# Will this change to a Trainium2 kernel pass its check?

The kernel runs 3 model parts in a row (vitl, musicgen, llama1b) on the 8 cores of one Trainium2 chip. It is written with Tile and Bass and kept as a source tree under src/, which a build step joins into one file. The check builds it, runs it in the instruction-level simulator with the race detector on, and compares the outputs with a reference. The source before the change passes.

## The change

~~~diff
--- a/src/common/core.py
+++ b/src/common/core.py
@@ -12,22 +12,24 @@
         return self.n
 class Section:
     def __init__(self, core, name):
-        self.core, self.name, self.done, self.others = core, name, {}, []
+        self.core, self.name, self.done, self.last = core, name, {}, []
         turn = core.turn % SETS
         core.turn += 1
-        self.pe, self.act, self.dve, self.pool, self.sp = (Count(s) for s in core.sets[turn])
+        self.counts = self.pe, self.act, self.dve, self.pool, self.sp = [Count(s) for s in core.sets[turn]]
     def __enter__(self):
         self.guard = self.core.tc.tile_critical(name=self.name, done=self.done)
         self.guard.__enter__()
         return self
     def ends(self, count, *tensors):
         self.done.setdefault((count.sem, count.n), []).extend(t[:] for t in tensors)
+    def until(self, count, *tensors):
+        self.last.append((count, tensors))
     def rest(self, *tensors):
-        self.others += [t[:] for t in tensors]
+        self.last += [(count, tensors) for count in self.counts]
     def __exit__(self, *exc):
-        for count in (self.pe, self.act, self.dve, self.pool, self.sp):
+        for count, tensors in [*self.last, *((count, ()) for count in self.counts)]:
             if count.n:
-                self.done.setdefault((count.sem, count.n), []).extend(self.others)
+                self.done.setdefault((count.sem, count.n), []).extend(t[:] for t in tensors)
         return self.guard.__exit__(*exc)
 class Core:
     def __init__(self, tc, ins, outs):
--- a/src/common/flip.py
+++ b/src/common/flip.py
@@ -16,5 +16,8 @@
         else:
             nc.scalar.wait_ge(s.pe.sem, n)
             s.act(nc.scalar.activation(out=w.hT[:, :, tile(t)], in_=src, func=F.Copy))
+    s.until(s.pe, w.norm, w.hT, k.consts.ident)
+    s.ends(s.dve, k.banks.of(w.h, 0, 0))
+    s.ends(s.act, k.banks.of(w.h, 1, 0))
     return s.dve.n, s.act.n
 
--- a/src/common/fold.py
+++ b/src/common/fold.py
@@ -8,8 +8,8 @@
                 for m in range(w.shape[2] // 128):
                     group(k, s, bank[:, col : col + 1], [(w[:, j, 128 * m : 128 * m + 128], vec.bf16(bias)[:, j : j + 1]) for j in range(8)])
                     col += 1
-            s.rest(*weights, vec.raw)
-        s.rest(bank)
+            s.until(s.pe, *weights, vec.raw)
+        s.until(s.pe, bank)
 def biases(k, name, parts, bank):
     nc, bank, col = k.nc, k.banks[bank], 0
     with k.section(name) as s:
@@ -20,14 +20,14 @@
                 s.dve(nc.vector.tensor_copy(out=out[:], in_=src))
             else:
                 s.dve(nc.vector.tensor_tensor(out=out[:], in0=src, in1=more, op=A.add))
-                s.rest(*k.tensors_of(more))
+                s.until(s.dve, *k.tensors_of(more))
             s.ends(s.dve, out)
-        s.rest(bank)
+        s.until(s.dve, bank)
 def scale(k, name, weights, vec, gain):
     with k.section(name) as s:
         for w in weights:
             for j in range(8):
                 s.dve(k.nc.vector.tensor_scalar(out=w[:, j, :], in0=w[:, j, :], scalar1=vec[gain][:, j : j + 1], scalar2=None, op0=A.mult))
             s.ends(s.dve, w)
-        s.rest(vec.wide)
+        s.until(s.dve, vec.wide)
 
--- a/src/common/mix.py
+++ b/src/common/mix.py
@@ -21,6 +21,8 @@
     for t in (0, 1):
         nc.tensor.wait_ge(s.dve.sem, mixed[t])
         send_tile(k, s, w, t, [(w.mixT[:, tile(t)], wo[:])])
+    s.until(s.pe, *b.probs, *k.flipT, w.mixT, wo, k.consts.ident)
+    s.until(s.dve, *k.tensors_of(bias))
 def flip_rows(k, s, w, t, vs):
     nc, b = k.nc, w
     bank, n = b16(k.banks.of(w.h, t, 0)), vs[0][1]
@@ -45,6 +47,6 @@
     s.act(nc.scalar.activation(out=w.send[t][:, LEFT], in_=left[0:TILE, :], func=F.Copy))
     nc.vector.wait_ge(s.pe.sem, n)
     s.dve(nc.vector.tensor_copy(out=w.send[t][:, RIGHT], in_=right[0:TILE, :]))
-    s.ends(s.act, w.send[t])
-    s.ends(s.dve, w.send[t])
+    s.ends(s.act, w.send[t], left)
+    s.ends(s.dve, w.send[t], right)
 
--- a/src/common/mlp.py
+++ b/src/common/mlp.py
@@ -11,4 +11,5 @@
 def down_half(k, s, w, weight):
     for t in (0, 1):
         send_tile(k, s, w, t, [(w.hidT[:, m, tile(t)], weight[:, m, :]) for m in range(4)])
+    s.until(s.pe, w.hidT, weight)
 
--- a/src/common/owner.py
+++ b/src/common/owner.py
@@ -11,7 +11,7 @@
             nc.tensor.matmul(bank, lhsT=lhsT, rhs=rows[:, cols], start=i == 0, stop=False)
     if OWN_WARM[w.h]:
         warm(k, s, k.banks.of(w.h, 1, 0), OWN_WARM[w.h])
-        s.rest(k.banks.of(w.h, 1, 0))
+        s.until(s.pe, k.banks.of(w.h, 1, 0))
     for t in (0, 1):
         for bank, cols in zip(banks, LR):
             ins = nc.tensor.matmul(bank, lhsT=k.consts.sel[:, t, :], rhs=w.recv[t][:, cols], start=False, stop=t == 1)
@@ -57,7 +57,12 @@
             top_part(k, s, w, banks, lambda i: (pe.sem, n))
         else:
             own_norm(k, s, w, banks, eps, low)
-            s.rest(*w.moments.all(), k.consts.power)
-        s.rest(*w.recv, w.top, k.consts.sel, k.banks.of(w.h, 0, 0), k.banks.of(w.h, 0, 1))
-        s.rest(*([w.low] if low else []), *k.tensors_of(*(x for pair in residual for x in pair), but=[w.top, w.low] if low else [w.top]))
+            s.until(s.dve, *w.moments.all())
+            s.until(s.pool, *w.moments.all(), k.consts.power)
+            s.until(s.act, w.moments.rs)
+        for count in (s.act, s.dve):
+            s.until(count, k.banks.of(w.h, 0, 0), k.banks.of(w.h, 0, 1))
+        s.until(s.pe, *w.recv, k.consts.sel)
+        s.until(s.dve, *([w.low, w.top] if low else []))
+        s.until(s.pe, *k.tensors_of(*(x for pair in residual for x in pair), but=[w.top, w.low] if low else [w.top]))
 
--- a/src/common/softmax.py
+++ b/src/common/softmax.py
@@ -33,5 +33,9 @@
         for head in (0, 1):
             p = b.probs[t][:, head, 0 : width[t]]
             s.dve(nc.vector.tensor_scalar(out=p, in0=p, scalar1=b.inv[t][:, head : head + 1], scalar2=None, op0=A.mult))
-        s.ends(s.dve, b.probs[t])
+        s.ends(s.dve, b.probs[t], b.total[t], b.inv[t])
+    s.until(s.act, *b.peak, *k.banks.half(w.h))
+    s.until(s.pe, w.qT)
+    if causal:
+        s.until(s.pe, k.consts.ident, k.consts.mask)
 
--- a/src/common/vectors.py
+++ b/src/common/vectors.py
@@ -15,7 +15,7 @@
     def widen(self):
         with self.k.section(f"{self.layer}_widen") as s:
             s.dve(self.k.nc.vector.tensor_copy(out=self.wide[:], in_=self.raw[:]))
-            s.rest(self.raw, self.wide)
+            s.until(s.dve, self.raw, self.wide)
     def __getitem__(self, name):
         return self.wide[:, self.at[name]]
     def bf16(self, name):
@@ -44,7 +44,8 @@
             p = s.pe(ins)
             nc.vector.wait_ge(s.pe.sem, p)
             s.dve(nc.vector.tensor_copy(out=self.wide[:], in_=k.banks[bank][:, 0:n]))
-            s.rest(self.row, self.wide, k.consts.ones, k.banks[bank])
+            s.until(s.pe, self.row, k.consts.ones)
+            s.until(s.dve, self.wide, k.banks[bank])
     def __getitem__(self, name):
         at = self.at[name]
         return self.wide[:, at.start // 128 : at.stop // 128]
--- a/src/common/warm.py
+++ b/src/common/warm.py
@@ -2,7 +2,7 @@
 def warm(k, s, bank, n):
     zero = k.consts.zero
     if n:
-        s.rest(zero)
+        s.until(s.pe, zero)
     for _ in range(n):
         k.nc.tensor.matmul(bank[:, 0:512], lhsT=zero[:, 0:128], rhs=zero[:], start=True, stop=True)
 
--- a/src/common/work.py
+++ b/src/common/work.py
@@ -20,6 +20,4 @@
         self.top = place("own", f"top{h}", [OWN, 1024], BF16)
         self.low = place("own", f"low{h}", [OWN, 1024], BF16)
         self.moments = Moments(k, "const", f"m{h}")
-    def softmax_rows(self):
-        return *self.probs, *self.peak, *self.total, *self.inv
 
--- a/src/llama1b/down.py
+++ b/src/llama1b/down.py
@@ -17,7 +17,9 @@
             else:
                 nc.vector.wait_ge(s.pe.sem, n)
                 s.dve(nc.vector.tensor_copy(out=p.send[q][:, cols], in_=bank))
-        s.rest(p.rows, p.hidT, p.send[q], *p.down, k.consts.odd8, k.banks[2 * q], k.banks[2 * q + 1])
+        s.until(s.pe, p.rows, p.hidT, *p.down, k.consts.odd8)
+        s.until(s.act, p.send[q], k.banks[2 * q])
+        s.until(s.dve, p.send[q], k.banks[2 * q + 1])
 def own(k, p, q):
     nc = k.nc
     with k.section(f"llama_own{q}") as s:
@@ -30,5 +32,7 @@
             else:
                 nc.vector.wait_ge(s.pe.sem, n)
                 s.dve(nc.vector.tensor_copy(out=p.y[q][:, cols], in_=bank))
-        s.rest(p.recv[q], p.y[q], k.consts.sel12, k.banks[4 + 2 * q], k.banks[5 + 2 * q])
+        s.until(s.pe, p.recv[q], k.consts.sel12)
+        s.until(s.act, p.y[q], k.banks[4 + 2 * q])
+        s.until(s.dve, p.y[q], k.banks[5 + 2 * q])
 
--- a/src/llama1b/gate.py
+++ b/src/llama1b/gate.py
@@ -23,5 +23,7 @@
             n = s.pe(ins)
             nc.vector.wait_ge(s.pe.sem, n)
             s.dve(nc.vector.tensor_copy(out=p.hidT[:, 4 * h : 4 * h + 4, :].rearrange("p m t -> p (m t)"), in_=b[:, 0 : 4 * ROWS]))
-        s.rest(p.hT, p.act, p.hid, p.hidT, p.scale, *p.gate, *p.up, k.consts.ident, *k.banks.t[0:4])
+        s.until(s.pe, p.hT, p.hid, *p.gate, *p.up, k.consts.ident)
+        s.until(s.act, p.scale)
+        s.until(s.dve, p.act, p.hidT, p.scale, *k.banks.t[0:4])
 
--- a/src/llama1b/rows.py
+++ b/src/llama1b/rows.py
@@ -21,7 +21,9 @@
                         s.act(nc.scalar.activation(out=dst, in_=src, func=F.Identity, bias=0.0, scale=g))
         s.ends(s.dve, p.hT)
         s.ends(s.act, p.hT)
-        s.rest(p.rows, k.consts.odd, p.vec.wide, k.banks[0], k.banks[1])
+        s.until(s.pe, p.rows, k.consts.odd)
+        s.until(s.dve, p.vec.wide, k.banks[0])
+        s.until(s.act, p.vec.wide, k.banks[1])
 def scale(k, p):
     nc = k.nc
     with k.section("llama_scale") as s:
@@ -30,5 +32,6 @@
         n = s.dve(nc.vector.tensor_scalar(out=p.scale[:, 1:2], in0=p.scale[:, 0:1], scalar1=1.0 / WIDTH, scalar2=EPS, op0=A.mult, op1=A.add))
         nc.gpsimd.wait_ge(s.dve.sem, n)
         s.pool(nc.gpsimd.tensor_tensor(out=p.scale[:, 2:3], in0=p.scale[:, 1:2], in1=k.consts.power[0:ROWS, :], op=A.pow))
-        s.rest(k.consts.power, p.picked, p.act, p.scale)
+        s.until(s.act, p.picked, p.act)
+        s.until(s.pool, k.consts.power, p.scale)
 
--- a/src/musicgen/attn.py
+++ b/src/musicgen/attn.py
@@ -11,14 +11,16 @@
         hT = lambda j: w.hT[:, j, :]
         q_and_k(k, s, w, hT, p.wq, p.wk, p.bias[:, 0:1], p.bias[:, 1:2])
         values(k, s, w, hT, p.wv)
-        s.rest(w.norm, w.hT, w.qT, w.kT, w.v, p.wq, p.wk, p.wv, p.bias, k.consts.ident, *k.banks.half(h))
+        s.until(s.pe, p.wq, p.wk, p.wv)
+        s.until(s.dve, w.qT, w.kT, p.bias, k.banks.of(h, 0, 1))
+        s.until(s.act, w.v, k.banks.of(h, 1, 1))
     with k.section(f"mg_rows{h}") as s:
         before = [(k.half[0].kT, 192)] if h else []
         softmax_half(k, s, w, lambda t: before + [(w.kT, 96 * t + 96)], causal=True)
-        s.rest(w.qT, w.kT, *([k.half[0].kT] if h else []), *w.softmax_rows(), k.consts.ident, k.consts.mask, *k.banks.half(h))
+        s.until(s.pe, w.kT, *([k.half[0].kT] if h else []))
 def mix(k, p, h):
     w = k.half[h]
     with k.section(f"mg_mix{h}") as s:
         mix_half(k, s, w, lambda t: [(k.half[c // 2].v[:, c % 2, :], 96) for c in range(2 * h + t + 1)], p.wo, p.bias[:, 2:3])
-        s.rest(*w.probs, *k.flipT, *(k.half[i].v for i in range(h + 1)), w.mixT, p.wo, p.bias, k.consts.ident, *k.banks.half(h))
+        s.until(s.pe, *(k.half[i].v for i in range(h + 1)))
 
--- a/src/musicgen/cross.py
+++ b/src/musicgen/cross.py
@@ -12,10 +12,11 @@
         q_and_k(k, s, w, lambda j: w.hT[:, j, :], p.cq, None, p.cbias[:], None)
         nc.tensor.wait_ge(s.dve.sem, s.dve.n)
         softmax_half(k, s, w, lambda t: [(p.kT, SOURCE)])
-        s.rest(w.norm, w.hT, w.qT, p.cq, p.cbias, p.kT, *w.softmax_rows(), k.consts.ident, *k.banks.half(h))
+        s.until(s.pe, p.cq, p.kT)
+        s.until(s.dve, p.cbias)
 def mix(k, p, h):
     w = k.half[h]
     with k.section(f"mg_cross_mix{h}") as s:
         mix_half(k, s, w, lambda t: [(p.v, SOURCE)], p.co, p.zero[:])
-        s.rest(*w.probs, *k.flipT, p.v, w.mixT, p.co, p.zero, k.consts.ident, *k.banks.half(h))
+        s.until(s.pe, p.v)
 
--- a/src/musicgen/mlp.py
+++ b/src/musicgen/mlp.py
@@ -12,10 +12,10 @@
             s.act(nc.scalar.activation(out=w.hidT[:, m, :], in_=bank, func=F.Gelu_apprx_tanh, bias=p.ubias[:, m : m + 1], scale=1.0))
         up_half(k, s, w, p.up, act)
         s.ends(s.act, w.hidT)
-        s.rest(w.norm, w.hT, p.up, p.ubias, k.consts.ident, *k.banks.half(h))
+        s.until(s.pe, p.up)
+        s.until(s.act, p.ubias, k.banks.of(h, 0, 1), k.banks.of(h, 1, 1))
 def down(k, p, h):
     w = k.half[h]
     with k.section(f"mg_down{h}") as s:
         down_half(k, s, w, p.down)
-        s.rest(w.hidT, p.down, *k.banks.half(h))
 
--- a/src/vitl/attn.py
+++ b/src/vitl/attn.py
@@ -4,10 +4,10 @@
     w = k.half[h]
     with k.section(f"vitl_rows{h}") as s:
         softmax_half(k, s, w, lambda t: [(k.half[i].kT, 192) for i in (0, 1)])
-        s.rest(w.qT, *(k.half[i].kT for i in (0, 1)), *w.softmax_rows(), *k.banks.half(h))
+        s.until(s.pe, *(k.half[i].kT for i in (0, 1)))
 def mix(k, p, h):
     w = k.half[h]
     with k.section(f"vitl_mix{h}") as s:
         mix_half(k, s, w, lambda t: [(k.half[c // 2].v[:, c % 2, :], 96) for c in range(4)], p.wo, p.cols["bv"])
-        s.rest(*w.probs, *k.flipT, *(k.half[i].v for i in (0, 1)), w.mixT, p.wo, p.cols.wide, k.consts.ident, *k.banks.half(h))
+        s.until(s.pe, *(k.half[i].v for i in (0, 1)))
 
--- a/src/vitl/enter.py
+++ b/src/vitl/enter.py
@@ -27,8 +27,9 @@
             nc.scalar.wait_ge(s.pool.sem, b)
             s.act(nc.scalar.activation(out=p.n[c][:], in_=p.x[c][:], func=F.Identity, bias=m.rs[:, 1:2], scale=m.rs[:, 0:1]))
             s.ends(s.act, p.n[c])
-            s.rest(p.x[c], *m.all())
-        s.rest(k.consts.power)
+            s.until(s.act, p.x[c], m.rs)
+            s.until(s.pool, m.raw, m.mv)
+        s.until(s.pool, k.consts.power)
 def flip(k, p):
     nc = k.nc
     gain, bias = p.first["g_a"], p.first["b_a"]
@@ -48,7 +49,9 @@
             for j in range(DVE_TILES, 8):
                 at = 128 * (j - DVE_TILES)
                 s.act(nc.scalar.activation(out=p.hT[:, j, cols], in_=hi[:, at : at + 128], func=F.Identity, bias=bias[:, j : j + 1], scale=gain[:, j : j + 1]))
-        s.rest(*p.n, p.hT, p.first.wide, k.consts.ident, *k.banks.t[0:6])
+        s.until(s.pe, *p.n, k.consts.ident)
+        s.until(s.dve, p.hT, p.first.wide, *k.banks.t[0:6:2])
+        s.until(s.act, p.hT, p.first.wide, *k.banks.t[1:6:2])
 def heads(k, p, h):
     w = k.half[h]
     with k.section(f"vitl_heads{h}") as s:
@@ -57,5 +60,7 @@
             warm(k, s, k.banks.of(h, 0, 1), HEADS_WARM)
         q_and_k(k, s, w, hT, p.wq, p.wk, p.cols["bq"], p.cols["bk"])
         values(k, s, w, hT, p.wv)
-        s.rest(w.qT, w.kT, w.v, p.hT, p.wq, p.wk, p.wv, p.cols.wide, k.banks.of(h, 0, 1), k.banks.of(h, 1, 1))
+        s.until(s.pe, p.hT, p.wq, p.wk, p.wv)
+        s.until(s.dve, w.qT, w.kT, p.cols.wide, k.banks.of(h, 0, 1))
+        s.until(s.act, w.v, k.banks.of(h, 1, 1))
 
--- a/src/vitl/mlp.py
+++ b/src/vitl/mlp.py
@@ -8,7 +8,7 @@
 def prepare(k, p):
     with k.section("vitl_gate_bias") as s:
         s.dve(k.nc.vector.tensor_scalar(out=p.bgate[:], in0=p.bup[:], scalar1=GATE, scalar2=None, op0=A.mult))
-        s.rest(p.bup, p.bgate)
+        s.until(s.dve, p.bup, p.bgate)
     fold.scale(k, "vitl_scale", [p.up], p.vec, "g_m")
 def up(k, p, h):
     w, nc, freed = k.half[h], k.nc, {}
@@ -29,10 +29,11 @@
                     freed[i] = s.dve(nc.vector.scalar_tensor_tensor(out=w.hidT[:, i, :], in0=src, scalar=p.bup[:, i : i + 1], in1=p.gate[i % 2][:], op0=A.add, op1=A.mult))
         up_half(k, s, w, p.up, act)
         s.ends(s.dve, w.hidT)
-        s.rest(w.norm, w.hT, p.up, p.bgate, p.bup, *p.gate, k.consts.ident, *k.banks.half(h))
+        s.until(s.pe, p.up)
+        s.until(s.act, p.bgate)
+        s.until(s.dve, p.bup, *p.gate, k.banks.of(h, 0, 1), k.banks.of(h, 1, 1))
 def down(k, p, h):
     w = k.half[h]
     with k.section(f"vitl_down{h}") as s:
         down_half(k, s, w, p.down)
-        s.rest(w.hidT, p.down, *k.banks.half(h))
 
~~~

## Review

The change turns many calls of rest into until or ends, which list tensors under the counts of named engines; rest itself stays. How do Section, done and the semaphore sets in src/common/core.py work before the change?

~~~text
$ cat -n src/common/core.py | sed -n '1,80p'
1	from concourse import mybir
2	from src.common.arena import Arena
3	from src.common.banks import Banks
4	ENGINES = ("pe", "act", "dve", "pool", "sp")
5	SETS = 8
6	class Count:
7	    def __init__(self, sem):
8	        self.sem, self.n = sem, 0
9	    def __call__(self, ins, by=1):
10	        ins.then_inc(self.sem, by)
11	        self.n += by
12	        return self.n
13	class Section:
14	    def __init__(self, core, name):
15	        self.core, self.name, self.done, self.others = core, name, {}, []
16	        turn = core.turn % SETS
17	        core.turn += 1
18	        self.pe, self.act, self.dve, self.pool, self.sp = (Count(s) for s in core.sets[turn])
19	    def __enter__(self):
20	        self.guard = self.core.tc.tile_critical(name=self.name, done=self.done)
21	        self.guard.__enter__()
22	        return self
23	    def ends(self, count, *tensors):
24	        self.done.setdefault((count.sem, count.n), []).extend(t[:] for t in tensors)
25	    def rest(self, *tensors):
26	        self.others += [t[:] for t in tensors]
27	    def __exit__(self, *exc):
28	        for count in (self.pe, self.act, self.dve, self.pool, self.sp):
29	            if count.n:
30	                self.done.setdefault((count.sem, count.n), []).extend(self.others)
31	        return self.guard.__exit__(*exc)
32	class Core:
33	    def __init__(self, tc, ins, outs):
34	        self.tc, self.nc, self.ins, self.outs = tc, tc.nc, ins, outs
35	        self.arena, self.banks = Arena(tc.nc), Banks(tc.nc)
36	        self.sets = [[tc.alloc_semaphore(f"s{i}_{e}") for e in ENGINES] for i in range(SETS)]
37	        self.turn = 0
38	    def section(self, name):
39	        return Section(self, name)
40	    def tensors_of(self, *views, but=()):
41	        found = {v.tensor.name: v.tensor for v in (x[:] for x in views)}
42	        for t in but:
43	            found.pop(t[:].tensor.name, None)
44	        return list(found.values())
~~~

Lines 23 to 30 give each rest tensor the final count of every engine that incremented. Sections take semaphores from eight sets in turn, core.py line 16. In src/common/owner.py, which engine reads or writes recv, top, low and the moments?

~~~text
$ cat -n src/common/owner.py | sed -n '1,65p'
1	from src.common.norm import scales
2	from src.common.ops import A, F, LEFT, OWN, RIGHT
3	from src.common.warm import OWN as OWN_WARM
4	from src.common.warm import warm
5	LR = (LEFT, RIGHT)
6	def sum_rows(k, s, w, residual):
7	    nc = k.nc
8	    banks = [k.banks.of(w.h, 0, i)[0:OWN, :] for i in (0, 1)]
9	    for bank, cols in zip(banks, LR):
10	        for i, (lhsT, rows) in enumerate(residual):
11	            nc.tensor.matmul(bank, lhsT=lhsT, rhs=rows[:, cols], start=i == 0, stop=False)
12	    if OWN_WARM[w.h]:
13	        warm(k, s, k.banks.of(w.h, 1, 0), OWN_WARM[w.h])
14	        s.rest(k.banks.of(w.h, 1, 0))
15	    for t in (0, 1):
16	        for bank, cols in zip(banks, LR):
17	            ins = nc.tensor.matmul(bank, lhsT=k.consts.sel[:, t, :], rhs=w.recv[t][:, cols], start=False, stop=t == 1)
18	            if t == 1:
19	                s.pe(ins)
20	    return banks
21	def top_part(k, s, w, banks, done):
22	    nc = k.nc
23	    for i in (1, 0):
24	        nc.scalar.wait_ge(*done(i))
25	        a = s.act(nc.scalar.activation(out=w.top[:, LR[i]], in_=banks[i], func=F.Copy))
26	    s.ends(s.act, w.top)
27	    return a
28	def own_norm(k, s, w, banks, eps, low):
29	    nc, m = k.nc, w.moments
30	    nc.vector.wait_ge(s.pe.sem, s.pe.n)
31	    stat = s.dve(nc.vector.bn_stats(out=m.raw[0:OWN, 0, :], in_=banks[0]))
32	    pe, act, dve = s.pe, s.act, s.dve
33	    top = top_part(k, s, w, banks, lambda i: (pe.sem, pe.n) if i else (dve.sem, stat))
34	    nc.vector.wait_ge(act.sem, top - 1)
35	    s.dve(nc.vector.bn_stats(out=m.raw[0:OWN, 1, :], in_=banks[1]))
36	    r, b = scales(k, s, m, OWN, eps)
37	    if w.h:
38	        nc.scalar.wait_ge(s.pool.sem, b)
39	        s.act(nc.scalar.activation(out=w.yn[:, LEFT], in_=banks[0], func=F.Identity, bias=m.rs[0:OWN, 1:2], scale=m.rs[0:OWN, 0:1]))
40	    else:
41	        nc.vector.wait_ge(s.pool.sem, r)
42	        nc.vector.wait_ge(act.sem, top)
43	        s.dve(nc.vector.tensor_scalar(out=w.yn[:, LEFT], in0=banks[0], scalar1=m.mv[0:OWN, 0:1], scalar2=m.rs[0:OWN, 0:1], op0=A.subtract, op1=A.mult))
44	        s.ends(s.dve, w.yn)
45	        nc.scalar.wait_ge(s.pool.sem, b)
46	    a = s.act(nc.scalar.activation(out=w.yn[:, RIGHT], in_=banks[1], func=F.Identity, bias=m.rs[0:OWN, 1:2], scale=m.rs[0:OWN, 0:1]))
47	    s.ends(s.act, w.yn)
48	    if low:
49	        nc.vector.wait_ge(act.sem, a)
50	        s.dve(nc.vector.tensor_tensor(out=w.low[:, LEFT], in0=banks[0], in1=w.top[:, LEFT], op=A.subtract))
51	        s.dve(nc.vector.tensor_tensor(out=w.low[:, RIGHT], in0=banks[1], in1=w.top[:, RIGHT], op=A.subtract))
52	def own(k, name, w, residual, eps=None, low=False):
53	    with k.section(name) as s:
54	        banks = sum_rows(k, s, w, residual)
55	        if eps is None:
56	            pe, n = s.pe, s.pe.n
57	            top_part(k, s, w, banks, lambda i: (pe.sem, n))
58	        else:
59	            own_norm(k, s, w, banks, eps, low)
60	            s.rest(*w.moments.all(), k.consts.power)
61	        s.rest(*w.recv, w.top, k.consts.sel, k.banks.of(w.h, 0, 0), k.banks.of(w.h, 0, 1))
62	        s.rest(*([w.low] if low else []), *k.tensors_of(*(x for pair in residual for x in pair), but=[w.top, w.low] if low else [w.top]))
~~~

The change adds lists to src/common/mix.py. Which engine makes the last access to probs, mixT, wo, the banks and send?

~~~text
$ cat -n src/common/mix.py | sed -n '1,55p'
1	from src.common.banks import b16
2	from src.common.ops import A, F, LEFT, RIGHT, TILE, tile
3	from src.common.warm import MIX, warm
4	def mix_half(k, s, w, values, wo, bias):
5	    nc, b = k.nc, w
6	    flipped, mixed = {}, {}
7	    for t in (0, 1):
8	        flipped[t] = flip_rows(k, s, w, t, values(t))
9	    warm(k, s, k.banks.of(w.h, 0, 1), MIX[w.h])
10	    for t in (0, 1):
11	        nc.tensor.wait_ge(*flipped[t])
12	        bank, vs = k.banks.of(w.h, t, 1), values(t)
13	        for head in (0, 1):
14	            r = slice(64 * head, 64 * head + 64)
15	            for i, (v, n) in enumerate(vs):
16	                col = (head * len(vs) + i) * TILE
17	                ins = nc.tensor.matmul(bank[r, 0:TILE], lhsT=v[0:n, r], rhs=k.flipT[t][0:n, col : col + TILE], start=i == 0, stop=i == len(vs) - 1)
18	        m = s.pe(ins)
19	        nc.vector.wait_ge(s.pe.sem, m)
20	        mixed[t] = s.dve(nc.vector.tensor_scalar(out=w.mixT[:, tile(t)], in0=bank[:, 0:TILE], scalar1=bias, scalar2=None, op0=A.add))
21	    for t in (0, 1):
22	        nc.tensor.wait_ge(s.dve.sem, mixed[t])
23	        send_tile(k, s, w, t, [(w.mixT[:, tile(t)], wo[:])])
24	def flip_rows(k, s, w, t, vs):
25	    nc, b = k.nc, w
26	    bank, n = b16(k.banks.of(w.h, t, 0)), vs[0][1]
27	    for head in (0, 1):
28	        for i in range(len(vs)):
29	            col = (head * len(vs) + i) * TILE
30	            ins = nc.tensor.transpose(bank[0:n, col : col + TILE], b.probs[t][:, head, n * i : n * i + n], k.consts.ident[0:TILE, 0:TILE])
31	    p, cols = s.pe(ins), 2 * len(vs) * TILE
32	    if t == 0:
33	        nc.scalar.wait_ge(s.pe.sem, p)
34	        return s.act.sem, s.act(nc.scalar.activation(out=k.flipT[t][0:n, 0:cols], in_=bank[0:n, 0:cols], func=F.Copy))
35	    nc.vector.wait_ge(s.pe.sem, p)
36	    return s.dve.sem, s.dve(nc.vector.tensor_copy(out=k.flipT[t][0:n, 0:cols], in_=bank[0:n, 0:cols]))
37	def send_tile(k, s, w, t, pairs):
38	    nc = k.nc
39	    left, right = k.banks.of(w.h, t, 0), k.banks.of(w.h, t, 1)
40	    for bank, cols in ((left, LEFT), (right, RIGHT)):
41	        for i, (lhsT, rhs) in enumerate(pairs):
42	            ins = nc.tensor.matmul(bank[0:TILE, :], lhsT=lhsT, rhs=rhs[:, cols], start=i == 0, stop=i == len(pairs) - 1)
43	        n = s.pe(ins)
44	    nc.scalar.wait_ge(s.pe.sem, n - 1)
45	    s.act(nc.scalar.activation(out=w.send[t][:, LEFT], in_=left[0:TILE, :], func=F.Copy))
46	    nc.vector.wait_ge(s.pe.sem, n)
47	    s.dve(nc.vector.tensor_copy(out=w.send[t][:, RIGHT], in_=right[0:TILE, :]))
48	    s.ends(s.act, w.send[t])
49	    s.ends(s.dve, w.send[t])
~~~

src/common/softmax.py holds the softmax that the change annotates with peak under act and total and inv under dve. Which engine reads and writes each of those and the banks?

~~~text
$ cat -n src/common/softmax.py | sed -n '1,45p'
1	from src.common.ops import A, F, TILE, X, tile
2	def scores(k, s, w, t, keys, causal):
3	    nc = k.nc
4	    for head in (0, 1):
5	        bank, r, at = k.banks.of(w.h, t, head), slice(64 * head, 64 * head + 64), 0
6	        for kT, n in keys:
7	            last = at + n == sum(n for _, n in keys)
8	            ins = nc.tensor.matmul(bank[0:TILE, at : at + n], lhsT=w.qT[r, tile(t)], rhs=kT[r, 0:n], start=at == 0, stop=last and not causal)
9	            at += n
10	        if causal:
11	            ins = nc.tensor.matmul(bank[0:TILE, at - TILE : at], lhsT=k.consts.ident[0:TILE, 0:TILE], rhs=k.consts.mask[:], start=False, stop=True)
12	        s.pe(ins)
13	    return at
14	def softmax_half(k, s, w, keys, causal=False):
15	    nc, b = k.nc, w
16	    width, peak, exp = {}, {}, {}
17	    for t in (0, 1):
18	        width[t] = scores(k, s, w, t, keys(t), causal)
19	        scored = s.pe.n
20	        for head in (0, 1):
21	            nc.vector.wait_ge(s.pe.sem, scored - 1 + head)
22	            peak[t, head] = s.dve(nc.vector.tensor_reduce(out=b.peak[t][:, head : head + 1], in_=k.banks.of(w.h, t, head)[0:TILE, 0 : width[t]],
23	                                                          axis=X, op=A.max, negate=True))
24	    for t in (0, 1):
25	        for head in (0, 1):
26	            nc.scalar.wait_ge(s.dve.sem, peak[t, head])
27	            exp[t] = s.act(nc.scalar.activation(out=b.probs[t][:, head, 0 : width[t]], in_=k.banks.of(w.h, t, head)[0:TILE, 0 : width[t]], func=F.Exp,
28	                                                bias=b.peak[t][:, head : head + 1], scale=1.0, accum_out=b.total[t][:, head : head + 1]))
29	    for t in (0, 1):
30	        nc.vector.wait_ge(s.act.sem, exp[t])
31	        r = s.dve(nc.vector.reciprocal(out=b.inv[t][:], in_=b.total[t][:]))
32	        nc.vector.wait_ge(s.dve.sem, r)
33	        for head in (0, 1):
34	            p = b.probs[t][:, head, 0 : width[t]]
35	            s.dve(nc.vector.tensor_scalar(out=p, in0=p, scalar1=b.inv[t][:, head : head + 1], scalar2=None, op0=A.mult))
36	        s.ends(s.dve, b.probs[t])
~~~

Which pages in docs explain done?

~~~text
$ grep -rnE 'done=|tile_critical|`done`' docs
(library or docs, not printed)
~~~

Which engine touches which bank in flip.py?

~~~text
$ grep -rnE 'k\.banks|nc\.(scalar|vector|gpsimd|tensor|sync)\.[a-z_]+\(|^def ' src/common/flip.py
4:def flip_half(k, s, w):
6:    warm(k, s, k.banks.of(w.h, 0, 0), FLIP[w.h])
8:        bank = b16(k.banks.of(w.h, t, 0))
10:            ins = nc.tensor.transpose(bank[:, TILE * j : TILE * j + TILE], w.norm[:, t, j::8], k.consts.ident[0:TILE, 0:TILE])
14:            nc.vector.wait_ge(s.pe.sem, n)
15:            s.dve(nc.vector.tensor_copy(out=w.hT[:, :, tile(t)], in_=src))
17:            nc.scalar.wait_ge(s.pe.sem, n)
18:            s.act(nc.scalar.activation(out=w.hT[:, :, tile(t)], in_=src, func=F.Copy))
~~~

flip.py lines 6 to 18 show the transposes on banks.of(h, t, 0), copied out by DVE for t 0 and act for t 1. The docs search pointed to 02-tile.md lines 118 to 160. What does the page say that a value of done stands for?

~~~text
$ cat -n docs/trainium-docs/programming-models/02-tile.md | sed -n '116,176p'
(library or docs, not printed)
~~~

The up sections call up_half of src/common/mlp.py after the flip. Which banks does it use, and does it touch any bank after the flip?

~~~text
$ cat -n src/common/mlp.py | sed -n '1,15p'
1	from src.common.mix import send_tile
2	from src.common.ops import group, tile
3	def up_half(k, s, w, weight, act):
4	    for pair in (0, 1):
5	        bank = k.banks.of(w.h, pair, 1)
6	        for i in (0, 1):
7	            m = 2 * pair + i
8	            group(k, s, bank[:, 192 * i : 192 * i + 192], [(weight[:, j, 128 * m : 128 * m + 128], w.hT[:, j, :]) for j in range(8)])
9	        for i in (0, 1):
10	            act(s, w, 2 * pair + i, bank[:, 192 * i : 192 * i + 192])
11	def down_half(k, s, w, weight):
12	    for t in (0, 1):
13	        send_tile(k, s, w, t, [(w.hidT[:, m, tile(t)], weight[:, m, :]) for m in range(4)])
~~~

norm.py holds Moments and scales. Which engine touches raw, mv and rs last there?

~~~text
$ cat -n src/common/norm.py | sed -n '1,25p'
1	from src.common.ops import A, F32
2	class Moments:
3	    def __init__(self, k, region, name):
4	        self.raw = k.arena.place(region, f"{name}_raw", [128, 2, 6], F32)
5	        self.mv = k.arena.place(region, f"{name}_mv", [128, 2], F32)
6	        self.rs = k.arena.place(region, f"{name}_rs", [128, 2], F32)
7	    def all(self):
8	        return self.raw, self.mv, self.rs
9	def scales(k, s, m, rows, eps):
10	    nc = k.nc
11	    nc.vector.wait_ge(s.dve.sem, s.dve.n)
12	    n = s.dve(nc.vector.bn_aggr(out=m.mv[0:rows, :], in_=m.raw[0:rows, :, :].rearrange("p a b -> p (a b)")))
13	    nc.vector.wait_ge(s.dve.sem, n)
14	    n = s.dve(nc.vector.tensor_scalar(out=m.mv[0:rows, 1:2], in0=m.mv[0:rows, 1:2], scalar1=eps, scalar2=None, op0=A.add))
15	    nc.gpsimd.wait_ge(s.dve.sem, n)
16	    r = s.pool(nc.gpsimd.tensor_tensor(out=m.rs[0:rows, 0:1], in0=m.mv[0:rows, 1:2], in1=k.consts.power[0:rows, :], op=A.pow))
17	    nc.gpsimd.wait_ge(s.pool.sem, r)
18	    b = s.pool(nc.gpsimd.tensor_scalar(out=m.rs[0:rows, 1:2], in0=m.mv[0:rows, 0:1], scalar1=m.rs[0:rows, 0:1],
19	                                       scalar2=-1.0, op0=A.mult, op1=A.mult))
20	    return r, b
~~~

In src/vitl/enter.py the change lists x and rs under act, raw and mv under pool. Who reads and writes them, and the banks 0 to 5?

~~~text
$ cat -n src/vitl/enter.py | sed -n '1,62p'
1	from src.common.banks import b16
2	from src.common.norm import scales
3	from src.common.ops import A, F
4	from src.common.warm import warm
5	from src.common.project import q_and_k, values
6	from src.vitl.config import EPS
7	HEADS_WARM = 0
8	WARM = (0, 0, 0)
9	DVE_TILES = 5
10	def load(k, p):
11	    for c in range(3):
12	        k.nc.sync.dma_start(out=p.x[c][:], in_=p.ins["x"][128 * c : 128 * c + 128, :])
13	def load_own(k, p):
14	    nc = k.nc
15	    pid = nc.gpsimd.partition_id()
16	    for c in range(4):
17	        rows = p.ins["x"][96 * c : 96 * c + 96, :]
18	        nc.gpsimd.dma_start(out=p.xown[c // 2][12 * (c % 2) : 12 * (c % 2) + 12, :], in_=rows[k.ds(pid * 12, 12), :])
19	def norm(k, p):
20	    nc = k.nc
21	    with k.section("vitl_norm") as s:
22	        for c in range(3):
23	            m = p.moments[c]
24	            for i in (0, 1):
25	                s.dve(nc.vector.bn_stats(out=m.raw[:, i, :], in_=p.x[c][:, 512 * i : 512 * i + 512]))
26	            _, b = scales(k, s, m, 128, EPS)
27	            nc.scalar.wait_ge(s.pool.sem, b)
28	            s.act(nc.scalar.activation(out=p.n[c][:], in_=p.x[c][:], func=F.Identity, bias=m.rs[:, 1:2], scale=m.rs[:, 0:1]))
29	            s.ends(s.act, p.n[c])
30	            s.rest(p.x[c], *m.all())
31	        s.rest(k.consts.power)
32	def flip(k, p):
33	    nc = k.nc
34	    gain, bias = p.first["g_a"], p.first["b_a"]
35	    with k.section("vitl_flip") as s:
36	        for c in range(3):
37	            cols = slice(128 * c, 128 * c + 128)
38	            warm(k, s, k.banks[2 * c], WARM[c])
39	            lo, hi = (b16(k.banks[2 * c + i]) for i in (0, 1))
40	            for j in range(8):
41	                bank, at = (lo, j) if j < DVE_TILES else (hi, j - DVE_TILES)
42	                n = s.pe(nc.tensor.transpose(bank[:, 128 * at : 128 * at + 128], p.n[c][:, j::8], k.consts.ident[:]))
43	            nc.vector.wait_ge(s.pe.sem, n - 8 + DVE_TILES)
44	            for j in range(DVE_TILES):
45	                s.dve(nc.vector.tensor_scalar(out=p.hT[:, j, cols], in0=lo[:, 128 * j : 128 * j + 128], scalar1=gain[:, j : j + 1],
46	                                              scalar2=bias[:, j : j + 1], op0=A.mult, op1=A.add))
47	            nc.scalar.wait_ge(s.pe.sem, n)
48	            for j in range(DVE_TILES, 8):
49	                at = 128 * (j - DVE_TILES)
50	                s.act(nc.scalar.activation(out=p.hT[:, j, cols], in_=hi[:, at : at + 128], func=F.Identity, bias=bias[:, j : j + 1], scale=gain[:, j : j + 1]))
51	        s.rest(*p.n, p.hT, p.first.wide, k.consts.ident, *k.banks.t[0:6])
52	def heads(k, p, h):
53	    w = k.half[h]
54	    with k.section(f"vitl_heads{h}") as s:
55	        hT = lambda j: p.hT[:, j, 192 * h : 192 * h + 192]
56	        if h == 0:
57	            warm(k, s, k.banks.of(h, 0, 1), HEADS_WARM)
58	        q_and_k(k, s, w, hT, p.wq, p.wk, p.cols["bq"], p.cols["bk"])
59	        values(k, s, w, hT, p.wv)
60	        s.rest(w.qT, w.kT, w.v, p.hT, p.wq, p.wk, p.wv, p.cols.wide, k.banks.of(h, 0, 1), k.banks.of(h, 1, 1))
~~~

By 02-tile.md, a tile listed at several values counts as finished only once each of those values is reached. norm.py and enter.py order dve, pool, then act. In gate.py, does DVE really make the last access to act, scale, hidT and banks 0 to 3?

~~~text
$ cat -n src/llama1b/gate.py | sed -n '1,30p'
1	from src.common.banks import b16
2	from src.common.ops import A, F, LEFT, RIGHT
3	from src.llama1b.config import ROWS
4	def gate(k, p):
5	    nc = k.nc
6	    r = p.scale[:, 2:3]
7	    with k.section("llama_gate") as s:
8	        for i in range(16):
9	            for w, b in ((p.gate, 2), (p.up, 0)):
10	                for h, cols in enumerate((LEFT, RIGHT)):
11	                    ins = nc.tensor.matmul(k.banks[b + h][0:ROWS, :], lhsT=p.hT[:, i, :], rhs=w[i // 4][:, i % 4, cols], start=i == 0, stop=i == 15)
12	        n = s.pe(ins)
13	        nc.scalar.wait_ge(s.pe.sem, n)
14	        for h, cols in enumerate((LEFT, RIGHT)):
15	            a = s.act(nc.scalar.activation(out=p.act[:, cols], in_=k.banks[2 + h][0:ROWS, :], func=F.Silu, bias=0.0, scale=r))
16	            nc.vector.wait_ge(s.act.sem, a)
17	            d = s.dve(nc.vector.scalar_tensor_tensor(out=p.hid[:, cols], in0=k.banks[h][0:ROWS, :], scalar=r, in1=p.act[:, cols], op0=A.mult, op1=A.mult))
18	            nc.tensor.wait_ge(s.dve.sem, d)
19	            b = b16(k.banks[2 + h])
20	            for m in range(4):
21	                at = 512 * h + 128 * m
22	                ins = nc.tensor.transpose(b[:, ROWS * m : ROWS * m + ROWS], p.hid[:, at : at + 128], k.consts.ident[0:ROWS, 0:ROWS])
23	            n = s.pe(ins)
24	            nc.vector.wait_ge(s.pe.sem, n)
25	            s.dve(nc.vector.tensor_copy(out=p.hidT[:, 4 * h : 4 * h + 4, :].rearrange("p m t -> p (m t)"), in_=b[:, 0 : 4 * ROWS]))
26	        s.rest(p.hT, p.act, p.hid, p.hidT, p.scale, *p.gate, *p.up, k.consts.ident, *k.banks.t[0:4])
~~~

src/vitl/mlp.py writes p.gate and w.hidT in up. Is every ACT access of the banks (h, pair, 1) and of p.gate followed by a waiting DVE access?

~~~text
$ cat -n src/vitl/mlp.py | sed -n '1,40p'
1	from src.common.flip import flip_half
2	from src.common import fold
3	from src.common.mlp import down_half, up_half
4	from src.common.ops import A, F
5	from src.vitl.config import GATE
6	def products(p):
7	    return [p.up], p.vec, "b_m", p.bup, p.cols["bup"]
8	def prepare(k, p):
9	    with k.section("vitl_gate_bias") as s:
10	        s.dve(k.nc.vector.tensor_scalar(out=p.bgate[:], in0=p.bup[:], scalar1=GATE, scalar2=None, op0=A.mult))
11	        s.rest(p.bup, p.bgate)
12	    fold.scale(k, "vitl_scale", [p.up], p.vec, "g_m")
13	def up(k, p, h):
14	    w, nc, freed = k.half[h], k.nc, {}
15	    with k.section(f"vitl_up{h}") as s:
16	        d, a = flip_half(k, s, w)
17	        nc.tensor.wait_ge(s.dve.sem, d)
18	        nc.tensor.wait_ge(s.act.sem, a)
19	        def act(s, w, m, bank):
20	            gate = p.gate[m % 2]
21	            nc.scalar.wait_ge(s.pe.sem, s.pe.n)
22	            if m >= 2:
23	                nc.scalar.wait_ge(s.dve.sem, freed[m - 2])
24	            n = s.act(nc.scalar.activation(out=gate[:], in_=bank, func=F.Sigmoid, bias=p.bgate[:, m : m + 1], scale=GATE))
25	            if m % 2:
26	                nc.vector.wait_ge(s.act.sem, n)
27	                for i in (m - 1, m):
28	                    src = k.banks.of(w.h, m // 2, 1)[:, 192 * (i % 2) : 192 * (i % 2) + 192]
29	                    freed[i] = s.dve(nc.vector.scalar_tensor_tensor(out=w.hidT[:, i, :], in0=src, scalar=p.bup[:, i : i + 1], in1=p.gate[i % 2][:], op0=A.add, op1=A.mult))
30	        up_half(k, s, w, p.up, act)
31	        s.ends(s.dve, w.hidT)
32	        s.rest(w.norm, w.hT, p.up, p.bgate, p.bup, *p.gate, k.consts.ident, *k.banks.half(h))
33	def down(k, p, h):
34	    w = k.half[h]
35	    with k.section(f"vitl_down{h}") as s:
36	        down_half(k, s, w, p.down)
37	        s.rest(w.hidT, p.down, *k.banks.half(h))
~~~

gate.py and vitl/mlp.py end each tensor with the engine that the change lists; lines 26 to 29 of vitl/mlp.py make DVE last on p.gate and the banks (h, pair, 1). Left open: the order that Tile picks for PE. Does the changed kernel pass?

## Verdict

1. Where the diff turns rest into until or ends, the final counts of every engine give way to the counts of the engines named for each tensor; rest still lists all of them. Empty lists keep each final count.
2. By 02-tile.md, where code behind a section with done= depends on how the body uses a listed tile, Tile makes it wait for the value listed for that tile, so a value reached before the last access may leave a race.
3. Softmax: DVE reads the banks and writes peak, then ACT waits and reads both (softmax.py 22 to 28). total and inv end on DVE.
4. Mix: PE waits for flipT (line 11); send_tile ends left on ACT and right on DVE. Flip: banks.of(h, 0, 0) ends on DVE, banks.of(h, 1, 0) on ACT, and up_half uses index 1.
5. Owner: top is written by ACT after PE's reads and read again by DVE when low is set; both are listed. Moments list dve, pool and act for rs; banks list act and dve.
6. vitl norm: ACT waits for Pool, which waits for DVE (norm.py 15). In vitl up the DVE pair waits for the later sigmoid (line 26).
7. Llama gate: the last DVE copy follows PE, which follows DVE after ACT.
8. Open: PE's order under the looser waits is weighed as likely harmless.

Forecast: passes.

## The check

~~~text
tile_stack_vitl_musicgen_llama1b.py: 38 modules, 1213 lines
Relative error of output 0 in the simulator: 3.859e-03
Relative error of output 1 in the simulator: 5.946e-03
Relative error of output 2 in the simulator: 6.979e-03
1 passed
~~~

## What the pass rests on

The run passed with relative errors 3.859e-03, 5.946e-03 and 6.979e-03, so no listed count was shown false. In mix.py send_tile, ACT is the last reader of left. Does the race detector report it if left is listed under PE instead?

In src/common/mix.py, send_tile lists left under the ACT count, which is reached after ACT has copied left into w.send. The next own section writes banks.of(h, 0, 0) from PE with residual matmuls that stand ahead of the reads of recv in owner.py. With left listed under PE instead, the entry from send_tile is reached once PE has filled left and right. PE may then overwrite it while ACT still reads.

~~~diff
--- a/src/common/mix.py
+++ b/src/common/mix.py
@@ -47,6 +47,7 @@
     s.act(nc.scalar.activation(out=w.send[t][:, LEFT], in_=left[0:TILE, :], func=F.Copy))
     nc.vector.wait_ge(s.pe.sem, n)
     s.dve(nc.vector.tensor_copy(out=w.send[t][:, RIGHT], in_=right[0:TILE, :]))
-    s.ends(s.act, w.send[t], left)
+    s.ends(s.act, w.send[t])
+    s.ends(s.pe, left)
     s.ends(s.dve, w.send[t], right)
 
~~~

Data race: the race detector should report a RaceCondition on a PSUM bank of index 0 of a tile, likely bank0 or bank2, between the ACT copy of send_tile and a later PE matmul.

~~~text
tile_stack_vitl_musicgen_llama1b.py: 38 modules, 1214 lines
E   concourse.bass_interp.WorkerRaceCondition: Worker process crashed during simulation: 1 (exit code 1), 2 (exit code 1), 3 (exit code 1), 4 (exit code 1), 5 (exit code 1), 6 (exit code 1), 7 (exit code 1), 8 (exit code 1)
E   Worker 1 raised bass_rust.PsumBankConflict: PSUM bank conflict (core 0): Activation READ(bank0) and the earlier PE WRITE(bank0) both use PSUM bank 0, partitions 0-31, and nothing orders them: the earlier instruction is PE instruction #328 and engine Activation is only synchronized with PE instructions through #315. Two engines may not access one 2048-byte PSUM bank within the same 32-partition quadrant at the same time, reads included and whether or not their bytes overlap (here partitions 0-23 on PE and 0-95 on Activation): the bank is one single-ported RAM per partition and the hardware does not arbitrate. On trn2 the NEFF runs to completion and NRT reports TRAINIUM_NC_ERROR_TYPE_PSUM_COLLISION (NRT_EXEC_COMPLETED_WITH_ERR, code 1004), a colliding read can return corrupted data and a colliding Activation or DVE write is mostly dropped; measured for every pairing of a PE write, an Activation read or write and a DVE read or write in one block, clean across quadrants and across banks. Order the two with a semaphore wait, or put them on different banks. (neuron-cc's scheduler fence
E   Prior Instruction I-1130 :  PE Matmult wait:S[s0_pe]>=6 out=[dt.float32@bank0_set:[[512, 24], [1, 512]]] in=[dt.bfloat16@timed_kernel/top0_116_set:[[1024, 24], [1, 512]], dt.bfloat16@timed_kernel/ident_242_set:[[128, 24], [1, 24]]] start_tensor_calc=True stop_tensor_calc=False tile_size=(32, 32) tile_position=(0, 0)  layer=timed_kernel
E   Current Instruction I-1074 : ACT Activation wait:S[DMAHOSTGEN3_88]>=16 out=[dt.bfloat16@timed_kernel/send0_94_set:[[1024, 96], [1, 512]]] in=[dt.float32@bank0_set:[[512, 96], [1, 512]], 0, 1, 0] func=ActivationFunctionType.Copy  update:S[s0_act]++1 layer=timed_kernel
E   Prior WRITE AP: PhysicalAccessPattern(ap=[[512, 24], [1, 512]], offset=0, dtype=dt.float32, dynamic_ap_info=None, memref='bank0', memsetref='bank0_set', shape_register=None, bass_ap=None)
E   Current READ AP: PhysicalAccessPattern(ap=[[512, 96], [1, 512]], offset=0, dtype=dt.float32, dynamic_ap_info=None, memref='bank0', memsetref='bank0_set', shape_register=None, bass_ap=None)
E   Prior Instruction Traceback:
E     File "test_sim_stack_vitl_musicgen_llama1b.py", line 1161, in test_tile_stack_vitl_musicgen_llama1b
E       _rtest()
E     File "test_sim_stack_vitl_musicgen_llama1b.py", line 867, in test_tile_stack_vitl_musicgen_llama1b
E       _ret = tile_stack_vitl_musicgen_llama1b_kernel(tc, ins, outs)
E     File "src/main.py:16, in tile_stack_vitl_musicgen_llama1b_kernel
E       schedule__run(tc, ins, outs)
E     File "src/schedule.py:38, in schedule__run
E       schedule__stages(k, v, m, l, outs)
E     File "src/schedule.py:67, in schedule__stages
E       vitl_own__result(k, v, 0)
E     File "src/vitl/own.py:9, in vitl_own__result
E       common_owner__own(k, f"vitl_out{h}", w, [(eye, w.top), (eye, w.low), (k.consts.ones[:], p.bdown)], musicgen_config__EPS)
E     File "src/common/owner.py:54, in common_owner__own
E       banks = common_owner__sum_rows(k, s, w, residual)
E     File "src/common/owner.py:11, in common_owner__sum_rows
E       nc.tensor.matmul(bank, lhsT=lhsT, rhs=rows[:, cols], start=i == 0, stop=False)
E   Current Instruction Traceback:
E     File "test_sim_stack_vitl_musicgen_llama1b.py", line 1161, in test_tile_stack_vitl_musicgen_llama1b
E       _rtest()
E     File "test_sim_stack_vitl_musicgen_llama1b.py", line 867, in test_tile_stack_vitl_musicgen_llama1b
E       _ret = tile_stack_vitl_musicgen_llama1b_kernel(tc, ins, outs)
E     File "src/main.py:16, in tile_stack_vitl_musicgen_llama1b_kernel
E       schedule__run(tc, ins, outs)
E     File "src/schedule.py:38, in schedule__run
E       schedule__stages(k, v, m, l, outs)
E     File "src/schedule.py:64, in schedule__stages
E       vitl_mlp__down(k, v, 0)
E     File "src/vitl/mlp.py:38, in vitl_mlp__down
E       common_mlp__down_half(k, s, w, p.down)
E     File "src/common/mlp.py:13, in common_mlp__down_half
E       common_mix__send_tile(k, s, w, t, [(w.hidT[:, m, common_ops__tile(t)], weight[:, m, :]) for m in range(4)])
E     File "src/common/mix.py:47, in common_mix__send_tile
E       s.act(nc.scalar.activation(out=w.send[t][:, common_ops__LEFT], in_=left[0:common_ops__TILE, :], func=common_ops__F.Copy))
E   (The other workers' errors are in this exception's `raised`, and on stderr.)
1 failed
~~~

## Why

In send_tile of src/common/mix.py, ACT copies left into w.send after PE fills it, and the changed kernel lists left under the ACT count that this copy raises. That version passed. With left listed under the PE count instead, worker 1 raised PsumBankConflict: the residual matmul of vitl_out0 (owner.py line 11) had written bank0 with nothing ordering it against the ACT copy in vitl_down0. This isolates the entry for left; the other reassigned tensors, and the order of PE left open in the verdict, were not tested singly. In these runs, the bank of left held where its done entries included an ACT count that covers the copy, and failed where its entry from send_tile named only the PE count that precedes that copy.

Read before the verdict: src/common/core.py:1-80, src/common/owner.py:1-65, src/common/mix.py:1-55, src/common/softmax.py:1-45, docs/trainium-docs/programming-models/02-tile.md:116-176, src/common/mlp.py:1-15, src/common/norm.py:1-25, src/vitl/enter.py:1-62, src/llama1b/gate.py:1-30, src/vitl/mlp.py:1-40.
